# Will this change to a Trainium2 kernel pass its check?

The kernel runs 3 model parts in a row (pythia, phi, minicpm) on the 8 cores of one Trainium2 chip. It is written with Tile and Bass and kept as a source tree under src/, which a build step joins into one file. The check builds it, runs it in the instruction-level simulator with the race detector on, and compares the outputs with a reference. The source before the change passes.

## The change

~~~diff
--- a/src/common/packer.py
+++ b/src/common/packer.py
@@ -1,5 +1,5 @@
 from random import Random
-SEED, ROUNDS, TRIES, MORE = 120, 12, 4000, 4000
+SEED, ROUNDS, TRIES, MORE = 113, 12, 4000, 4000
 class Bundle:
     def __init__(self, slots):
         self.slots, self.first, self.last = slots, slots[0].first, slots[0].last
--- a/src/minicpm/config.py
+++ b/src/minicpm/config.py
@@ -31,7 +31,7 @@
 ROW_END = ROW_SIN + 32
 WARM = dict(
     THIN2=(2, 1), THIN4=(4, 1), THIN6=(6, 1),
-    TAIL=(3, 1), BEFORE_FETCH=(5, 8), MIX=(2, 7), X2=(0, 14), ACTIVATION=(2, 4), SHARES=(0, 6),
+    TAIL=(3, 1), BEFORE_FETCH=(5, 8), MIX=(2, 10), X2=(0, 20), ACTIVATION=(2, 4), SHARES=(0, 6),
 )
 def input_shard_spec():
     return {
--- a/src/minicpm/plan.py
+++ b/src/minicpm/plan.py
@@ -36,7 +36,8 @@
     hold(AHEAD, SCORES, sel4=[B, BL], sel=[B, BL, 64], gcb=[P, C]),
     hold(AHEAD, CONTEXT, idp=[P, 2, H]),
     hold(AHEAD, SCORES, F32, mask=[B, CORES], cm=[B, KV], sm=[B, ROT], m7=[B, 2]),
-    hold(AHEAD, FFN, ones=[P, P], s4=[P, B]),
+    hold(CACHE, FFN, ones=[P, P]),
+    hold(AHEAD, FFN, s4=[P, B]),
     hold(GIVEN, FFN, gmt=[P, KT_D]),
     hold(AHEAD, FFN, F32, mhalf=[P, BL]),
     hold(AHEAD, FRONT, wukt=[HE, HL, 2, P]),
--- a/src/minicpm/queries.py
+++ b/src/minicpm/queries.py
@@ -7,11 +7,12 @@
 )
 from src.minicpm.exchanges import send_new_latent, send_queries
 from src.minicpm.keys import new_latent_rows, rot_evacuations, rot_transposes
+def first_constants(env):
+    env.dve.memset(env.ones[:], 1.0)
 def constants(env):
     env.pool.memset(env.qr[:], 0.0)
     env.pool.memset(env.qe[:], 0.0)
     env.pool.memset(env.cm[:], 1.0)
-    env.dve.memset(env.ones[:], 1.0)
     env.dve.memset(env.mhalf[:], -0.5)
     for row in (ROW_COS, ROW_SIN):
         copy(env.dve, env.rows[:, row + 16 : row + 32], env.rows[:, row : row + 16])
--- a/src/schedule.py
+++ b/src/schedule.py
@@ -90,6 +90,7 @@
     stream.run("minicpm_cache_loads", minicpm_loads.cache_loads(three))
     one.rows[3].store(one, ROW)
     stream.run("minicpm_w_uv", minicpm_loads.w_uv(three))
+    minicpm_queries.first_constants(three)
     phi_down.first_tile(two)
     store_behind(one, one.rows[2], exchange.triggers[-1])
     enter("phi.last")
~~~

## Review

The change moves the ones memset earlier, gives ones a new hold scope, reseeds the packer and lengthens two warm-up entries. Where in src/ are ones, the CACHE scope, MIX, X2 and SEED set and used?

~~~text
$ grep -rnE '\bones\b|\bCACHE\b|\bAHEAD\b|\bSEED\b|"MIX"|"X2"|\bMIX\b|\bX2\b|WARM' src
src/common/packer.py:2:SEED, ROUNDS, TRIES, MORE = 120, 12, 4000, 4000
src/common/packer.py:103:    for seed in range(SEED, SEED + ROUNDS):
src/common/vectors.py:22:def row_to_all_by_pe(env, acc, row, ones):
src/common/vectors.py:23:    env.mm(acc, ones[0:1, :], row, start=True)
src/minicpm/mix.py:4:from src.minicpm.config import B, CORES, HE, HL, KT_D, NL, WARM
src/minicpm/mix.py:58:    warm_bank(env, *WARM["BEFORE_FETCH"])
src/minicpm/mix.py:61:    warm_bank(env, *WARM["MIX"])
src/minicpm/mix.py:70:    warm_bank(env, *WARM["X2"])
src/minicpm/queries.py:14:    env.dve.memset(env.ones[:], 1.0)
src/minicpm/queries.py:27:    row_to_all_by_pe(env, _rows_everywhere(env), env.rows[:, 0:ROW_END], env.ones)
src/minicpm/queries.py:29:        env.mm(cols[64:96, n : n + 1], env.rows[:, row : row + 32], env.ones[0:1, 0:1])
src/minicpm/config.py:32:WARM = dict(
src/minicpm/config.py:34:    TAIL=(3, 1), BEFORE_FETCH=(5, 8), MIX=(2, 7), X2=(0, 14), ACTIVATION=(2, 4), SHARES=(0, 6),
src/minicpm/plan.py:7:GIVEN, EARLY, CACHE, AHEAD, FRONT, TRAVEL, SCORES, CONTEXT, MIX, FFN = (
src/minicpm/plan.py:19:    hold(EARLY, MIX, xs=[B, NL]),
src/minicpm/plan.py:22:    stream(EARLY, AHEAD, wuk=[P, 2, HL * HE]),
src/minicpm/plan.py:26:    stream(CACHE, SCORES, rot1=[P, 32, ROT]),
src/minicpm/plan.py:28:    stream(CACHE, CONTEXT, **{f"lat{i}": [P, ST, C] for i in range(1, BL)}),
src/minicpm/plan.py:29:    stream(CACHE, MIX, wuv=[P, 2, H, HE]),
src/minicpm/plan.py:30:    stream(AHEAD, MIX, wo=[P, 4, 5, NL]),
src/minicpm/plan.py:34:    hold(AHEAD, FRONT, rope=[P, ROT]),
src/minicpm/plan.py:35:    hold(AHEAD, FRONT, F32, cs=[P, 2], nsin=[P, 1]),
src/minicpm/plan.py:36:    hold(AHEAD, SCORES, sel4=[B, BL], sel=[B, BL, 64], gcb=[P, C]),
src/minicpm/plan.py:37:    hold(AHEAD, CONTEXT, idp=[P, 2, H]),
src/minicpm/plan.py:38:    hold(AHEAD, SCORES, F32, mask=[B, CORES], cm=[B, KV], sm=[B, ROT], m7=[B, 2]),
src/minicpm/plan.py:39:    hold(AHEAD, FFN, ones=[P, P], s4=[P, B]),
src/minicpm/plan.py:41:    hold(AHEAD, FFN, F32, mhalf=[P, BL]),
src/minicpm/plan.py:42:    hold(AHEAD, FRONT, wukt=[HE, HL, 2, P]),
src/minicpm/plan.py:46:    hold(AHEAD, SCORES, qe=[P, 2, BL, 64], qr=[P, BL, 64]),
src/minicpm/plan.py:48:    hold(GIVEN, MIX, mrecv=[P, 640]),
src/minicpm/plan.py:63:    hold(CONTEXT, MIX, ctxt=[P, 2, BL, H]),
src/minicpm/plan.py:64:    hold(MIX, MIX, mixt=[P, 5, 4, B]),
src/minicpm/plan.py:65:    hold(MIX, MIX, late=True, mixrow=[P, 640]),
src/minicpm/plan.py:66:    hold(MIX, FFN, part=[P, NL], x2s=[B, KT_D, B]),
src/minicpm/plan.py:71:    banks(AHEAD, AHEAD, vectors=5, w_uk_turned=(7, 2)),
src/minicpm/plan.py:79:    banks(MIX, MIX, mixed=(0, 1, 2), mix_turned=(7, 0, 1, 3, 4), w_o=(2, 6), x2_turned=(3, 4)),
src/minicpm/plan.py:81:    banks(MIX, MIX, rows_before=(1, 2)),
src/minicpm/plan.py:82:    banks(MIX, FFN, gate_up=5, out=6),
src/minicpm/attention.py:6:from src.minicpm.config import B, C, CORES, H, HL, ROW, SCALE, WARM
src/minicpm/attention.py:101:    warm_bank(env, *WARM["THIN4"])
(48 lines in all)
~~~

The grep showed ones held at src/minicpm/plan.py line 39 in AHEAD, and a CACHE stage in line 7; MIX and X2 warm-ups run in src/minicpm/mix.py lines 61 and 70. What do the plan's stages, holds and banks look like?

~~~text
$ cat -n src/minicpm/plan.py | sed -n '1,80p'
1	from src.common.arena import banks, by_cut, each, hold, stream
2	from src.common.base import F32, P
3	from src.minicpm.config import (
4	    B, BL, C, CORES, D, FIRST_WG, FIRST_WQ, FL, H, HE, HL, HQ, KT_D, KT_F, KV, NB, NL, REM, ROT, ROW, ROW_END, ST, WD_CHUNKS,
5	    WG_CHUNKS, WQ_CHUNKS,
6	)
7	GIVEN, EARLY, CACHE, AHEAD, FRONT, TRAVEL, SCORES, CONTEXT, MIX, FFN = (
8	    "phi.qk", "phi.v", "phi.down", "phi.last",
9	    "minicpm.queries", "minicpm.travel", "minicpm.scores", "minicpm.context", "minicpm.mix", "minicpm.ffn",
10	)
11	def w_q(n0, n1):
12	    return dict(list(by_cut("wq", WQ_CHUNKS, lambda n: [P, n * HL * HQ + 32]).items())[n0:n1])
13	def w_gate_up(n0, n1):
14	    return dict(list(by_cut("wg", WG_CHUNKS, lambda n: [P, 2, n, FL]).items())[n0:n1])
15	def pairs(**shapes):
16	    return {k: v for name, shape in shapes.items() for k, v in each(name, [shape] * 2).items()}
17	PLAN = [
18	    hold(GIVEN, FFN, x=[B, D]),
19	    hold(EARLY, MIX, xs=[B, NL]),
20	    stream(GIVEN, FRONT, gat=[P, KT_D], rows=[1, ROW_END]),
21	    stream(EARLY, FRONT, wkv=[P, KT_D, KV]),
22	    stream(EARLY, AHEAD, wuk=[P, 2, HL * HE]),
23	    stream(GIVEN, FRONT, **w_q(0, FIRST_WQ)),
24	    stream(EARLY, FRONT, **w_q(FIRST_WQ, len(WQ_CHUNKS))),
25	    stream(EARLY, SCORES, rot0=[P, 32, ROT]),
26	    stream(CACHE, SCORES, rot1=[P, 32, ROT]),
27	    stream(EARLY, CONTEXT, lat0=[P, ST, C]),
28	    stream(CACHE, CONTEXT, **{f"lat{i}": [P, ST, C] for i in range(1, BL)}),
29	    stream(CACHE, MIX, wuv=[P, 2, H, HE]),
30	    stream(AHEAD, MIX, wo=[P, 4, 5, NL]),
31	    stream(FRONT, FFN, **w_gate_up(0, FIRST_WG)),
32	    stream(TRAVEL, FFN, **w_gate_up(FIRST_WG, len(WG_CHUNKS) - 1)),
33	    stream(SCORES, FFN, **w_gate_up(len(WG_CHUNKS) - 1, len(WG_CHUNKS))),
34	    hold(AHEAD, FRONT, rope=[P, ROT]),
35	    hold(AHEAD, FRONT, F32, cs=[P, 2], nsin=[P, 1]),
36	    hold(AHEAD, SCORES, sel4=[B, BL], sel=[B, BL, 64], gcb=[P, C]),
37	    hold(AHEAD, CONTEXT, idp=[P, 2, H]),
38	    hold(AHEAD, SCORES, F32, mask=[B, CORES], cm=[B, KV], sm=[B, ROT], m7=[B, 2]),
39	    hold(AHEAD, FFN, ones=[P, P], s4=[P, B]),
40	    hold(GIVEN, FFN, gmt=[P, KT_D]),
41	    hold(AHEAD, FFN, F32, mhalf=[P, BL]),
42	    hold(AHEAD, FRONT, wukt=[HE, HL, 2, P]),
43	    hold(FRONT, FRONT, xt=[P, KT_D, B], qt=[HQ, HL * B], junk=[B, D]),
44	    hold(FRONT, FRONT, F32, ssum=[B, 1], ra=[B, 1], rab=[B, HQ], rat=[HQ, B]),
45	    hold(FRONT, SCORES, late=True, qsend=[B, HL * ROW], kvsend=[B, KV]),
46	    hold(AHEAD, SCORES, qe=[P, 2, BL, 64], qr=[P, BL, 64]),
47	    hold(GIVEN, SCORES, qrecv=[B, HL * ROW], kvrecv=[B, KV]),
48	    hold(GIVEN, MIX, mrecv=[P, 640]),
49	    hold(GIVEN, FFN, x2t=[P, KT_D, B], precv=[P, CORES, NB]),
50	    hold(FRONT, SCORES, rott=[P, BL * 4, P]),
51	    hold(TRAVEL, SCORES, kt0=[P, ST, P, 2]),
52	    hold(SCORES, SCORES, **{f"kt{i}": [P, ST, P, 2] for i in range(1, BL)}),
53	    hold(FRONT, SCORES, dexp=[B, CORES, KV]),
54	    hold(FRONT, SCORES, F32, nrow=[B, KV], nturn=[B, ROT]),
55	    hold(SCORES, SCORES, squares=[P, C], ncol=[P, 2, 6]),
56	    hold(SCORES, SCORES, F32, ssq=[P, 2], rst=[P, 2]),
57	    hold(SCORES, CONTEXT, nlat=[P, 2, C + ROT]),
58	    hold(SCORES, CONTEXT, F32, snew=[P, 2]),
59	    hold(SCORES, CONTEXT, pm=[P, 8, P, 2]),
60	    hold(CONTEXT, CONTEXT, **pairs(ptw=[P, 2, 8, H, 2], dg=[P, 2, H])),
61	    hold(SCORES, CONTEXT, F32, **pairs(mx=[P, 4], m4=[P, 1], nb=[P, 1], sums=[P, 5])),
62	    hold(CONTEXT, CONTEXT, F32, **pairs(total=[P, 1], rs=[P, 1], rsb=[P, 2, H])),
63	    hold(CONTEXT, MIX, ctxt=[P, 2, BL, H]),
64	    hold(MIX, MIX, mixt=[P, 5, 4, B]),
65	    hold(MIX, MIX, late=True, mixrow=[P, 640]),
66	    hold(MIX, FFN, part=[P, NL], x2s=[B, KT_D, B]),
67	    stream(CONTEXT, FFN, wdr=[REM, D], **by_cut("wd", WD_CHUNKS, lambda n: [P, n, D]), wdl0=[P, D // 2], wdl1=[P, D // 2]),
68	    hold(FFN, FFN, F32, gz=[P, 224], r2=[P, 1]),
69	    hold(FFN, FFN, h2t=[P, KT_D, B], sq2=[P, KT_D, B], sqs=[P, B], hid=[P, 224], hidt=[P, KT_F, B], hidr=[REM, B]),
70	    hold(FFN, FFN, psend=[P, CORES, NB], fin=[P, NB]),
71	    banks(AHEAD, AHEAD, vectors=5, w_uk_turned=(7, 2)),
72	    banks(FRONT, FRONT, x_turned=(0, 1), q=6, rms=7, latent=2, absorbed=(0, 1), rotated=7),
73	    banks(FRONT, FRONT, rope_turned=(5, 4)),
74	    banks(TRAVEL, SCORES, early_turned=(2, 6, 0, 1, 3, 4, 2, 6)),
75	    banks(SCORES, SCORES, lat_turned=(4, 5, 6, 7)),
76	    banks(SCORES, SCORES, newest=(6, 7), newest_turned=4, newest_scores=4, q_turned=(5, 0, 1)),
77	    banks(SCORES, CONTEXT, scores0=(0, 1, 2, 3), scores1=(4, 5, 6, 7)),
78	    banks(CONTEXT, CONTEXT, weights0=(0, 1, 2, 3), weights1=(1, 3, 4, 5, 1, 3), context=(0, 2), spread=(2, 6)),
79	    banks(MIX, MIX, mixed=(0, 1, 2), mix_turned=(7, 0, 1, 3, 4), w_o=(2, 6), x2_turned=(3, 4)),
80	    banks(TRAVEL, TRAVEL, first_rows=(7, 4)),
~~~

The plan gave holds as (first stage, last stage) with ones at line 39 in phi.last. What stands around the insertion point in src/schedule.py and where does phi.down begin?

~~~text
$ cat -n src/schedule.py | sed -n '80,150p'
80	    buffers = phi_exchanges.buffers(two) + minicpm_exchanges.buffers(three)
81	    exchange.open(Block(phi_exchanges.NAMES + minicpm_exchanges.NAMES, buffers, sent=0))
82	    minicpm_queries.query_padding(three, minicpm_loads.FIRST_CHUNKS)
83	    stream.run("minicpm_first_loads", minicpm_loads.first_loads(three))
84	    phi_qkv.run_qk(two)
85	    enter("phi.v")
86	    minicpm_queries.query_padding(three, minicpm_loads.LATE_CHUNKS)
87	    stream.run("minicpm_early_loads", minicpm_loads.early_loads(three))
88	    phi_qkv.run_v(two)
89	    enter("phi.down")
90	    stream.run("minicpm_cache_loads", minicpm_loads.cache_loads(three))
91	    one.rows[3].store(one, ROW)
92	    stream.run("minicpm_w_uv", minicpm_loads.w_uv(three))
93	    phi_down.first_tile(two)
94	    store_behind(one, one.rows[2], exchange.triggers[-1])
95	    enter("phi.last")
96	    minicpm_queries.ahead(three)
97	    phi_down.fold_matrices(two)
98	    phi_down.run_before(two, lambda rows: hand_to_minicpm(two, three, rows))
99	def hand_to_minicpm(two, three, rows):
100	    arrived = hand_over(two, "next", three.x[:], rows.unsqueeze(1), own=(two.pool, three.xs[:].unsqueeze(1)))
101	    three.stream.run("minicpm_w_o", minicpm_loads.w_o(three), two.exchange.mark())
102	    two.exchange.store(two.sp, two.rank(two.sp), two.out[0 : three.x.shape[0], :], three.x[:], row=ROW)
103	    return arrived
104	def store_behind(env, rows, sent):
105	    env.stream.wait(sent)
106	    rows.store(env, ROW)
107	def store_phi(two):
108	    two.stream.wait(two.exchange.mark())
109	    for rows in two.rows:
110	        rows.store(two)
111	def run_minicpm(program, one, two, three):
112	    enter, exchange, stream = program.arena.enter, program.exchange, program.stream
113	    enter("minicpm.queries")
114	    three.by_hand()
115	    gate_up = minicpm_loads.gate_up(three)
116	    stream.run("minicpm_gate_up_load0", gate_up([0]))
117	    arrived = minicpm_queries.run(three)
118	    enter("minicpm.travel")
119	    stream.run("minicpm_gate_up_load1", gate_up([1, 2]), arrived)
120	    banks = [three.ps[n] for n in phi_plan.BEHIND_BANKS]
121	    phi_down.run_behind(two, banks, minicpm_mix.two_banks(three, "first_rows"))
122	    minicpm_keys.early_latents(three, 0)
123	    enter("minicpm.scores")
124	    stream.run("minicpm_gate_up_load3", gate_up([3]))
125	    minicpm_attention.run_scores(three, lambda: phi_down.add_residual(two, 1, two.pool))
126	    enter("minicpm.context")
127	    down = minicpm_loads.down_loads(three)
128	    minicpm_attention.run_context(three)
129	    enter("minicpm.mix")
130	    minicpm_mix.run(
131	        three,
132	        lambda: phi_down.send_second_tile(two),
133	        lambda accs: phi_down.finish_tile(two, 1, accs),
134	        lambda arrived: stream.run("minicpm_first_down_loads", down[:2], arrived),
135	        lambda: stream.run("minicpm_down_loads", down[2:], exchange.mark()),
136	    )
137	    enter("minicpm.ffn")
138	    minicpm_ffn.run(three, lambda: store_phi(two))
~~~

The grep showed the packer's seed loop at src/common/packer.py line 103. How does the search score a layout?

~~~text
$ cat -n src/common/packer.py | sed -n '1,80p'
1	from random import Random
2	SEED, ROUNDS, TRIES, MORE = 120, 12, 4000, 4000
3	class Bundle:
4	    def __init__(self, slots):
5	        self.slots, self.first, self.last = slots, slots[0].first, slots[0].last
6	        self.size, self.name = sum(s.size for s in slots), slots[0].name
7	        self.late, self.loaded = slots[0].late, slots[0].loaded
8	    def settle(self, at):
9	        for slot in self.slots:
10	            slot.offset, at = at, at + slot.size
11	def bundles(slots, small=2048, most=5120):
12	    groups = {}
13	    for s in sorted(slots, key=lambda s: s.name):
14	        groups.setdefault((s.first, s.last, s.late, s.loaded) if s.size <= small else s, []).append(s)
15	    for group in groups.values():
16	        part = []
17	        for slot in group:
18	            if part and sum(s.size for s in part) + slot.size > most:
19	                yield Bundle(part)
20	                part = []
21	            part.append(slot)
22	        yield Bundle(part)
23	def _cost(a, b, careful):
24	    first, second = (a, b) if a.last < b.first else (b, a)
25	    gap = second.first - first.last
26	    if min(first.last, second.first) < careful - 1 or gap > 2:
27	        return 0
28	    return (0, 8, 4)[gap] if first.late else (0, 3, 1)[gap] if second.loaded else int(gap == 1)
29	LOW, HIGH, CHEAP = range(3)
30	class Layout:
31	    def __init__(self, parts, room, careful):
32	        meets = lambda a, b: a.first <= b.last and b.first <= a.last
33	        self.parts, self.room, self.size, n = parts, room, [b.size for b in parts], range(len(parts))
34	        self.meeting = [[j for j in n if j != i and meets(parts[i], parts[j])] for i in n]
35	        near = [[(j, _cost(parts[i], parts[j], careful)) for j in n if not meets(parts[i], parts[j])] for i in n]
36	        self.near = [[(j, w) for j, w in mine if w] for mine in near]
37	        self.later = [[(j, w) for j, w in mine if j > i] for i, mine in enumerate(self.near)]
38	    def lay(self, order, at, start, policy):
39	        room, size, placed = self.room, self.size, [False] * len(self.size)
40	        for i in order[:start]:
41	            placed[i] = True
42	        for i in order[start:]:
43	            want, free, low = size[i], [], 0
44	            for a, b in sorted((at[j], at[j] + size[j]) for j in self.meeting[i] if placed[j]):
45	                if low + want <= a:
46	                    free += [low, a - want]
47	                low = max(low, b)
48	            if low + want <= room:
49	                free += [low, room - want]
50	            at[i], placed[i] = self.choose(i, free, at, placed, policy[i]) if free else low, True
51	    def choose(self, i, free, at, placed, policy):
52	        if policy == LOW:
53	            return min(free)
54	        if policy == HIGH:
55	            return max(free)
56	        size = self.size
57	        near = [(at[j], at[j] + size[j], w) for j, w in self.near[i] if placed[j]]
58	        return min(free, key=lambda x: (sum(w for a, b, w in near if a < x + size[i] and x < b), x))
59	    def judge(self, at):
60	        size, room, cost, pairs = self.size, self.room, 0, []
61	        for i, mine in enumerate(self.later):
62	            x, y = at[i], at[i] + size[i]
63	            for j, w in mine:
64	                if at[j] < y and x < at[j] + size[j]:
65	                    cost += w
66	                    pairs.append((i, j, w))
67	        return (sum(max(0, x + s - room) for x, s in zip(at, size)), cost), pairs
68	def search(layout, order, random):
69	    n, left = len(order), TRIES
70	    at, policy = [0] * n, [LOW] * n
71	    layout.lay(order, at, 0, policy)
72	    score, pairs = layout.judge(at)
73	    while left > 0:
74	        left -= 1
75	        beyond = [i for i in order if at[i] + layout.size[i] > layout.room]
76	        if not beyond and pairs and random.random() < 0.8:
77	            beyond = random.choices(pairs, [w for _, _, w in pairs])[0][:2]
78	        one = random.choice(beyond or order)
79	        tried, new, kinds, i, move = list(order), list(at), policy, order.index(one), random.random()
80	        if move < 0.2 and not score[0]:
~~~

The new call lands after stream.run minicpm_w_uv in phi.down, after line 92. Packing scores a layout by overflow beyond room first, then by a cost: src/common/packer.py adds a weight for slots that share bytes though their stage spans do not meet, set by the stage gap and by late and loaded (lines 23-28 and 59-67). What does the arena check?

~~~text
$ cat -n src/common/arena.py | sed -n '1,80p'
1	from math import prod
2	from src.common.base import BF16, F32, P, STAGES
3	from src.common.packer import pack
4	SBUF_BYTES = 212832
5	CAREFUL = "phi.up"
6	ALIGN = 32
7	N_BANKS = 8
8	BANK = 2048
9	SIZE = {BF16: 2}
10	class Stay:
11	    def __init__(self, name, first, last):
12	        self.name, self.first, self.last = name, STAGES.index(first), STAGES.index(last)
13	    def meets(self, other):
14	        return self.first <= other.last and other.first <= self.last
15	    def check(self, name, stage):
16	        assert self.first <= stage <= self.last, f"{name} has no place in {STAGES[stage]}"
17	class Slot(Stay):
18	    def __init__(self, name, shape, dtype, first, last, bufs, late, loaded):
19	        super().__init__(name, first, last)
20	        self.shape, self.dtype, self.bufs, self.late, self.loaded = shape, dtype, bufs, late, loaded
21	        self.offset, self.made, self.tile = 0, 0, None
22	    @property
23	    def step(self):
24	        return -(-prod(self.shape[1:]) * SIZE.get(self.dtype, 4) // ALIGN) * ALIGN
25	    @property
26	    def size(self):
27	        return self.step * self.bufs
28	    @property
29	    def end(self):
30	        return self.offset + self.size
31	class Banks(Stay):
32	    def __init__(self, name, first, last, numbers):
33	        super().__init__(name, first, last)
34	        self.numbers, self.taken = numbers if isinstance(numbers, tuple) else (numbers,), 0
35	        assert all(0 <= n < N_BANKS for n in self.numbers), name
36	    def next(self):
37	        self.taken += 1
38	        return self.numbers[(self.taken - 1) % len(self.numbers)]
39	    def of(self, i):
40	        self.taken += 1
41	        return self.numbers[i]
42	def hold(first, last, /, dtype=BF16, bufs=1, late=False, loaded=False, **shapes):
43	    return [Slot(name, shape, dtype, first, last, bufs, late, loaded) for name, shape in shapes.items()]
44	def stream(first, last, /, **shapes):
45	    return hold(first, last, loaded=True, **shapes)
46	def banks(first, last, /, **numbers):
47	    return [Banks(name, first, last, n) for name, n in numbers.items()]
48	def each(name, shapes):
49	    return {f"{name}{i}": shape for i, shape in enumerate(shapes)}
50	def by_cut(name, cuts, shape):
51	    return each(name, (shape(k1 - k0) for k0, k1 in cuts))
52	def find_cut(cuts, k):
53	    return next((i, k - k0) for i, (k0, k1) in enumerate(cuts) if k0 <= k < k1)
54	class Arena:
55	    def __init__(self, stack, tc, plans):
56	        stays = [(f"{layer}.{s.name}", s) for layer, plan in plans.items() for part in plan for s in part]
57	        self.slots = {name: s for name, s in stays if isinstance(s, Slot)}
58	        self.banks = {name: s for name, s in stays if isinstance(s, Banks)}
59	        assert len(self.slots) + len(self.banks) == len(stays), "a plan has a name twice"
60	        beyond, _ = pack(self.slots.values(), SBUF_BYTES, STAGES.index(CAREFUL))
61	        assert not beyond, f"{beyond} bytes have no place: {self.usage()}"
62	        self.sbuf = stack.enter_context(tc.sbuf_pool(name="arena", bufs=1))
63	        self.psum = stack.enter_context(tc.psum_pool(name="banks", bufs=1))
64	        self.stage = 0
65	    def enter(self, stage):
66	        assert STAGES.index(stage) >= self.stage, f"{stage} is over"
67	        self.stage = STAGES.index(stage)
68	    def make(self, name):
69	        s = self.slots[name]
70	        s.check(name, self.stage)
71	        offset = s.offset + s.made % s.bufs * s.step
72	        s.made += 1
73	        return self.sbuf.tile(s.shape, s.dtype, name=name.replace(".", "_"), offset=offset)
74	    def tile(self, name):
75	        s = self.slots.get(name)
76	        if s is None:
77	            assert name + "0" in self.slots, f"no plan has {name}"
78	            return [self.tile(f"{name}{i}") for i in range(len(self.slots)) if f"{name}{i}" in self.slots]
79	        if s.tile is None:
80	            s.tile = self.make(name)
~~~

The grep showed the ones memset at src/minicpm/queries.py line 14 and reads at lines 27 and 29. What else runs in constants around the ones memset?

~~~text
$ cat -n src/minicpm/queries.py | sed -n '1,75p'
1	from src.common.base import ACT, ALU, AX, BF16, F32, P
2	from src.common.evacuate import copy
3	from src.common.norm import inverse_root, row_squares
4	from src.common.vectors import row_to_all_by_pe
5	from src.minicpm.config import (
6	    B, BL, C, CORES, D, EPS, H, HE, HL, HQ, KT_D, KV, ROT, ROW, ROW_COS, ROW_END, ROW_GC, ROW_SIN, WQ_CHUNKS,
7	)
8	from src.minicpm.exchanges import send_new_latent, send_queries
9	from src.minicpm.keys import new_latent_rows, rot_evacuations, rot_transposes
10	def constants(env):
11	    env.pool.memset(env.qr[:], 0.0)
12	    env.pool.memset(env.qe[:], 0.0)
13	    env.pool.memset(env.cm[:], 1.0)
14	    env.dve.memset(env.ones[:], 1.0)
15	    env.dve.memset(env.mhalf[:], -0.5)
16	    for row in (ROW_COS, ROW_SIN):
17	        copy(env.dve, env.rows[:, row + 16 : row + 32], env.rows[:, row : row + 16])
18	def query_padding(env, chunks):
19	    for i in chunks:
20	        a, b = WQ_CHUNKS[i]
21	        env.pool.memset(env.numbered("wq", i)[:, (b - a) * HL * HQ :], 0.0)
22	def _rows_everywhere(env):
23	    return env.vectors[:, 16 : 16 + ROW_END]
24	def rope_constants(env):
25	    dve, ident = env.dve, env.ident
26	    cols = env.vectors = env.bank("vectors", [P, 512])
27	    row_to_all_by_pe(env, _rows_everywhere(env), env.rows[:, 0:ROW_END], env.ones)
28	    for n, row in enumerate((ROW_COS, ROW_SIN)):
29	        env.mm(cols[64:96, n : n + 1], env.rows[:, row : row + 32], env.ones[0:1, 0:1])
30	    dve.tensor_copy(env.cs[64:96, :], cols[64:96, 0:2])
31	    q = slice(64, 96)
32	    cos, sin = env.cs[q, 0:1], env.cs[q, 1:2]
33	    dve.tensor_scalar(env.nsin[q, :], sin, -1.0, None, ALU.mult)
34	    dve.tensor_scalar(env.rope[q, :], ident[q, 64:96], cos, None, ALU.mult)
35	    dve.scalar_tensor_tensor(env.rope[q, 0:16], ident[q, 80:96], env.nsin[q, :], env.rope[q, 0:16], ALU.mult, ALU.add)
36	    dve.scalar_tensor_tensor(env.rope[q, 16:32], ident[q, 64:80], sin, env.rope[q, 16:32], ALU.mult, ALU.add)
37	def new_latent_constants(env):
38	    dve, ident = env.dve, env.ident
39	    small = ident[0:B, 0:B].rearrange("p (r i) -> p r i", i=BL)
40	    dve.tensor_reduce(env.mask[:], small, AX.X, ALU.add)
41	    with env.nc.allow_low_precision("sums of one-hot rows are exact"):
42	        dve.tensor_reduce(env.sel4[:], small.rearrange("p r i -> p i r"), AX.X, ALU.add)
43	    dve.tensor_copy(env.sel[:], env.sel4[:].unsqueeze(2).to_broadcast([B, BL, 64]))
44	    rows = _rows_everywhere(env)
45	    cos, sin = rows[0:B, ROW_COS : ROW_COS + ROT], rows[0:B, ROW_SIN : ROW_SIN + ROT]
46	    m7 = env.mask[:, CORES - 1 : CORES]
47	    dve.tensor_scalar(env.m7[:, 0:1], m7, -1.0, None, ALU.mult)
48	    dve.tensor_scalar(env.cm[:, KV - ROT :], cos, -1.0, m7, ALU.add, ALU.mult)
49	    dve.tensor_scalar(env.cm[:, KV - ROT :], env.cm[:, KV - ROT :], 1.0, None, ALU.add)
50	    dve.tensor_scalar(env.sm[:, 0:16], sin[:, 0:16], env.m7[:, 0:1], None, ALU.mult)
51	    dve.tensor_scalar(env.sm[:, 16:32], sin[:, 0:16], m7, None, ALU.mult)
52	    dve.tensor_copy(env.gcb[:], rows[:, ROW_GC : ROW_GC + C])
53	    dve.tensor_copy(env.idp[:], ident[:].rearrange("p (s m) -> p s m", s=2)[:, :, 0:H])
54	def late_constants(env):
55	    with env.nc.allow_low_precision("sums of one-hot rows are exact"):
56	        env.dve.tensor_reduce(env.s4[:], env.ident[:].rearrange("p (g b) -> p b g", g=4), AX.X, ALU.add)
57	def transpose_x(env):
58	    for half in range(2):
59	        out = env.whole16("x_turned", half)[:, 0 : 10 * B].rearrange("p (t b) -> p t b", b=B)
60	        tiles = slice(10 * half, 10 * half + 10)
61	        for t in range(10):
62	            env.tr(out[:, t, :], env.x[:, 10 * half + t :: KT_D], env.ident[0:B, 0:B])
63	        gain = env.gat[:, tiles].unsqueeze(2).to_broadcast([P, 10, B])
64	        env.dve.tensor_tensor(env.xt[:, tiles, :], out, gain, ALU.mult)
65	def rms_of_x(env):
66	    inverse_root(env, env.ra[:], env.ssum[:], D, EPS, env.mhalf)
67	    copy(env.dve, env.rab[:], env.ra[:].to_broadcast([B, HQ]))
68	def rms_to_columns(env):
69	    out = env.whole("rms")[0:HQ, 0:B]
70	    env.tr(out, env.rab[:], env.identf[0:B, 0:B])
71	    copy(env.dve, env.rat[:], out)
72	def project_new_latent(env):
73	    down = env.whole("latent")[0:B, 0:KV]
74	    for t in range(KT_D):
75	        env.mm(down, env.xt[:, t, :], env.wkv[:, t, :], start=t == 0)
~~~

Hazards: ones and other slots may move with the seed, so tenant order and remote receive buffers may change; ones in phi.down may wait on older tenants; longer warm-ups in banks 2 and 0; overflow beyond room asserts. The definition of phi's stages matters for who lies under the new ones place in phi.down. What are phi's holds and their last stages?

~~~text
$ cat -n src/phi/plan.py | sed -n '1,80p'
1	from src.common.arena import banks, by_cut, each, hold, stream
2	from src.common.base import F32, N_CORES, P
3	from src.phi.config import (
4	    CHUNKS, CW, D, DC, E, EARLY_QKS, FIRST_CUTS, FIRST_PART, FL, HEAD, HL, JT, KC, KD, KS, MID_CUT, MID_DOWNS, NL, NORM_CUT, ROT, ROWS,
5	    T, TT, TW, UP_CUTS, UP_DOWNS,
6	)
7	FIRST, EARLY, LATE, BEFORE, UP, MID, NORM, QK, V, DOWN, LAST = (
8	    "pythia.up", "pythia.down", "pythia.late", "pythia.last",
9	    "phi.up", "phi.mid", "phi.norm", "phi.qk", "phi.v", "phi.down", "phi.last",
10	)
11	TAIL, TRAVEL, SCORES, SUMMED, STORED = (
12	    "minicpm.queries", "minicpm.travel", "minicpm.scores", "minicpm.mix", "minicpm.ffn",
13	)
14	def w_up(n0, n1):
15	    return dict(list(by_cut("wup", UP_CUTS, lambda n: [P, n, FL]).items())[n0:n1])
16	def some(name, first, end, shape):
17	    return {f"{name}{i}": shape for i in range(first, end)}
18	def both_parts(stage, name, first, end):
19	    return [
20	        stream(stage, LAST, **some(f"{name}_a", first, end, [P, FIRST_PART * CW])),
21	        stream(stage, TRAVEL, **some(f"{name}_b", first, end, [P, D - FIRST_PART * CW])),
22	    ]
23	BEHIND_BANKS = (3, 5)
24	PLAN = [
25	    stream(FIRST, UP, **w_up(0, FIRST_CUTS)),
26	    hold(EARLY, BEFORE, gain_bias=[2 * KS, DC]),
27	    hold(EARLY, MID, late=True, x=[P, TT, D]),
28	    stream(EARLY, UP, **w_up(FIRST_CUTS, MID_CUT)),
29	    stream(EARLY, MID, **w_up(MID_CUT, NORM_CUT)),
30	    stream(EARLY, NORM, **w_up(NORM_CUT, len(UP_CUTS))),
31	    stream(EARLY, QK, **some("wqk", 0, EARLY_QKS, [P, 2, KC, NL])),
32	    stream(LATE, QK, **some("wqk", EARLY_QKS, KS, [P, 2, KC, NL])),
33	    hold(EARLY, NORM, late=True, cos=[P, TT, ROT], sin=[P, TT, ROT], bup=[P, JT]),
34	    hold(EARLY, UP, F32, stats=[P, TT, KS * 6], eps=[P, 1]),
35	    hold(LATE, NORM, xg0=[P, KC, TT, P + 2]),
36	    hold(LATE, NORM, F32, gbf=[P, KD, 2]),
37	    hold(EARLY, V, F32, mask=[P, P]),
38	    hold(LATE, UP, F32, mv=[P, TT, 2], s32=[P, 2, TT]),
39	    hold(LATE, UP, parts0=[P, 2, TT], parts1=[P, 2, TT]),
40	    hold(BEFORE, NORM, late=True, biases=[1, len(ROWS), NL]),
41	    hold(UP, NORM, late=True, bout=[P, 2, NL]),
42	    hold(UP, NORM, xg1=[P, KD - KC, TT, P + 2]),
43	    hold(UP, NORM, F32, scaled=[P, KC, T]),
44	    hold(UP, NORM, F32, 2, shifts=[P, KC, T]),
45	    hold(UP, V, F32, cos2=[P, TT, 2, ROT], sin2=[P, TT, 2, ROT], spread=[P, 2, T], bupf=[P, JT]),
46	    hold(UP, V, bqkv=[P, 3, NL]),
47	    hold(UP, DOWN, xres=[P, TT, NL]),
48	    hold(UP, DOWN, F32, bsum=[P, NL]),
49	    stream(BEFORE, V, **each("wv", [[P, KC, NL]] * KS)),
50	    hold(NORM, V, F32, saved=[P, JT, TT, P + 2]),
51	    hold(UP, V, hT=[P, KD, T]),
52	    *both_parts(BEFORE, "wdown", 0, UP_DOWNS),
53	    *both_parts(MID, "wdown", UP_DOWNS, MID_DOWNS),
54	    *both_parts(NORM, "wdown", MID_DOWNS, JT),
55	    *both_parts(NORM, "wo", 0, 3),
56	    hold(QK, V, qk=[P, TT, 2 * HL, E], qkT=[E, 2 * HL, T]),
57	    hold(QK, V, F32, qk_full=[P, 2, NL], rot_a=[P, 2 * HL, 2 * ROT], rot_b=[P, 2 * HL, 2 * ROT]),
58	    hold(QK, V, F32, neg=[P, TT, HL], up_bias=[P, JT]),
59	    hold(QK, DOWN, F32, sums=[P, TT, HL]),
60	    hold(QK, DOWN, p0=[P, HL, P], p1=[P, HL, T], v=[P, TT, NL]),
61	    hold(QK, TRAVEL, hid=[P, JT, T]),
62	    hold(QK, LAST, recvh=[HEAD, N_CORES, NL]),
63	    hold(QK, TRAVEL, recv0=[P, D]),
64	    hold(QK, SUMMED, recv1=[P, D]),
65	    hold(LAST, SUMMED, select0=[P, 32], select1=[P, 32]),
66	    hold(DOWN, DOWN, pT=[P, HL, 3 * P], mix=[P, TT, 3 * P], mixT0=[P, 3, P]),
67	    hold(DOWN, TRAVEL, mixT1=[P, 3, P]),
68	    hold(DOWN, DOWN, F32, inverse=[P, TT, HL]),
69	    hold(DOWN, TRAVEL, late=True, partial0=[P, D]),
70	    hold(LAST, SUMMED, partial1=[P, D]),
71	    hold(DOWN, DOWN, F32, total0=[P, NL]),
72	    hold(DOWN, SCORES, F32, late=True, total1=[P, NL]),
73	    hold(LAST, TRAVEL, late=True, head=[HEAD, NL]),
74	    hold(LAST, LAST, F32, two=[HEAD, 2, NL]),
75	    hold(TRAVEL, SCORES, late=True, mine0=[P, TW]),
76	    hold(SUMMED, STORED, late=True, mine1=[P, TW]),
77	    banks(BEFORE, BEFORE, gains=5),
78	    banks(BEFORE, UP, turned=(6, 7)),
79	    banks(UP, UP, up=(0, 1, 2, 3, 4, 5), spread=7),
80	    banks(QK, QK, qk=(6, 0)),
~~~

The phi plan showed its stages, with hid and the _b chunks kept to minicpm.travel. How does phi/down.py order its work in first_tile?

~~~text
$ cat -n src/phi/down.py | sed -n '1,80p'
1	from concourse import bass
2	from src.common.base import ALU, AX
3	from src.common.evacuate import add, copy
4	from src.common.partials import sum_cores
5	from src.common.pipeline import copied
6	from src.common.vectors import add_to_residual
7	from src.common.weave import Woven
8	from src.phi.attention import mix_values, transpose_p, turn_mix
9	from src.phi.config import BEFORE, BEHIND, CHUNKS, CW, FIRST_PART, JT, N_CORES, NL, P, REST, RUNS, SHARED, TOKS, TT, TW
10	from src.phi.exchanges import scatter_head, scatter_tokens, send_rows
11	def weight(env, name, j, c):
12	    part, c = ("a", c) if c < FIRST_PART else ("b", c - FIRST_PART)
13	    return env.numbered(f"{name}_{part}", j)[:, c * CW : (c + 1) * CW]
14	def weights(env, part):
15	    return [*(env.numbered(f"wdown_{part}", j) for j in range(JT)), *(env.numbered(f"wo_{part}", j) for j in range(3))]
16	def hidden_products(env, acc, tt, c, j0, j1, **ends):
17	    tokens = slice(tt * P, (tt + 1) * P)
18	    for j in range(j0, j1):
19	        start, stop = ends.get("first") == j, ends.get("last") == j
20	        last = env.pe.matmul(acc, env.hid[:, j, tokens], weight(env, "wdown", j, c), start=start, stop=stop)
21	    return last
22	def mix_products(env, acc, tt, c, stop=False):
23	    for j in range(2):
24	        mix = env.numbered("mixT", tt)[:, j, :]
25	        last = env.pe.matmul(acc, mix, weight(env, "wo", j, c), start=False, stop=stop and j == 1)
26	    return last
27	def rest_products(env, tt, accs, start):
28	    for n, (acc, c) in enumerate(accs):
29	        rows = slice(n * REST, (n + 1) * REST)
30	        env.pe.matmul(acc, env.numbered("mixT", tt)[rows, 2, :], weight(env, "wo", 2, c)[rows], start=start, stop=False)
31	def first_tile(env):
32	    acc = [env.bank("sums0", [P, CW]) for _ in range(CHUNKS)]
33	    steps = [(j, c) for j in range(JT) for c in range(CHUNKS)]
34	    mlp = Woven([lambda j=j, c=c: hidden_products(env, acc[c][:], 0, c, j, j + 1, first=0) for j, c in steps]).run
35	    mlp(8)
36	    transpose_p(env, 0)
37	    mlp(3)
38	    transpose_p(env, 1)
39	    mlp(4)
40	    mix_values(env, 0)
41	    mlp(2)
42	    mix_values(env, 1)
43	    prepare_residual(env)
44	    env.rank(env.dve)
45	    mlp(5)
46	    turn_mix(env, 0)
47	    mlp(4)
48	    turn_mix(env, 1)
49	    mlp()
50	    partial = env.numbered("partial", 0)
51	    for c0, c1 in SHARED:
52	        rest_products(env, 0, [(acc[c][:], c) for c in range(c0, c1)], start=False)
53	        for c in range(c0, c1):
54	            mix_products(env, acc[c][:], 0, c, stop=True)
55	            copy(env.act if c % 2 else env.dve, chunk(partial, c), acc[c][:])
56	    add_residual(env, 0, env.dve)
57	    scatter_head(env, partial)
58	def chunk(tile, c):
59	    return tile[:, c * CW : (c + 1) * CW]
60	def second_tile(env, c0, c1, banks=None):
61	    tt, chunks, part = 1, range(c0, c1), "a" if c1 <= FIRST_PART else "b"
62	    partial, banks = env.numbered("partial", 1), banks or [env.bank("sums1", [P, CW]) for _ in chunks]
63	    def step(n):
64	        c, acc = chunks[n], banks[n][:]
65	        def fill():
66	            if n == 0:
67	                rest_products(env, tt, [(bank[:], c) for bank, c in zip(banks, chunks)], start=True)
68	            mix_products(env, acc, tt, c)
69	            return hidden_products(env, acc, tt, c, 0, JT, last=JT - 1)
70	        return copied(env, fill, acc, chunk(partial, c), [banks[n]])
71	    steps = [step(n) for n in range(len(chunks))]
72	    finished = [env.hid, env.numbered("mixT", tt), partial, *weights(env, part)]
73	    env.pipeline.run(steps, len(steps), [env.act], finished, name=f"phi_down_{c0}")
74	def prepare_residual(env):
75	    for tt in range(TT):
76	        add_to_residual(env, env.total[tt][:], env.xres[:, tt, :], env.bsum[:])
77	def sum_head(env):
78	    sum_cores(env.dve, env.head[:], env.recvh[:], None, env.two[:], env.exchange.arrivals_only)
79	def fold_matrices(env):
80	    for tt, tok in enumerate(TOKS):
~~~

sum_head at src/phi/down.py line 78 reads recvh with arrivals_only. Which lines of src/ use arrivals_only, pipeline.run and env.ones?

~~~text
$ grep -rnE 'arrivals_only|pipeline\.run|env\.ones|no_wait|scatter_columns|scatter_head|gather_columns|send_rows\(|def send_|finished =' src
src/pythia/sums.py:1:from src.common.exchange import Block, scatter_columns
src/pythia/sums.py:25:    scatter_columns(env.exchange, f"sum{i}", here, part(env, n).rearrange("p s c n -> p s (c n)"), arrive=False)
src/pythia/sums.py:29:    sum_cores(env.dve, env.numbered("mine", i)[:], env.groups[i][:], env.xres[:, i], env.two, env.exchange.arrivals_only)
src/pythia/down.py:36:        finished = [env.parts[n]] * (c == c1 - 1) + [bank] * (k >= end - 4)
src/pythia/down.py:43:        env.pipeline.run(steps, 4, [env.act], through_with, name=f"pythia_down{first}")
src/pythia/up.py:26:    env.pipeline.run([step(f) for f in todo], 4, [env.act], [env.bup, *env.wup, env.hmT], name="pythia_up")
src/common/handover.py:3:from src.common.exchange import gather_columns
src/common/handover.py:7:    return gather_columns(env.exchange, name, x, mine, 1)
src/common/order.py:5:def no_wait(tc, inst, others, reason):
src/common/exchange.py:4:from src.common.order import no_wait, wait_for
src/common/exchange.py:97:    def arrivals_only(self, reader):
src/common/exchange.py:98:        return no_wait(self.tc, reader, self.triggers, "the arrivals cover the data")
src/common/exchange.py:101:def scatter_columns(exchange, name, recv, mine, arrive=True):
src/common/exchange.py:110:def gather_columns(exchange, name, recv, mine, runs):
src/phi/down.py:10:from src.phi.exchanges import scatter_head, scatter_tokens, send_rows
src/phi/down.py:57:    scatter_head(env, partial)
src/phi/down.py:72:    finished = [env.hid, env.numbered("mixT", tt), partial, *weights(env, part)]
src/phi/down.py:73:    env.pipeline.run(steps, len(steps), [env.act], finished, name=f"phi_down_{c0}")
src/phi/down.py:78:    sum_cores(env.dve, env.head[:], env.recvh[:], None, env.two[:], env.exchange.arrivals_only)
src/phi/down.py:93:            env.exchange.arrivals_only(env.mm(acc[32 * g : 32 * g + 32, :], select, part, start=True))
src/phi/down.py:96:    send_rows(env, tt)
src/phi/down.py:109:def send_second_tile(env):
src/phi/exchanges.py:1:from src.common.exchange import scatter_columns, scatter_rows
src/phi/exchanges.py:8:def scatter_head(env, partial):
src/phi/exchanges.py:10:    scatter_columns(env.exchange, "head", env.recvh[:], mine)
src/phi/exchanges.py:15:def send_rows(env, tt):
src/minicpm/queries.py:14:    env.dve.memset(env.ones[:], 1.0)
src/minicpm/queries.py:27:    row_to_all_by_pe(env, _rows_everywhere(env), env.rows[:, 0:ROW_END], env.ones)
src/minicpm/queries.py:29:        env.mm(cols[64:96, n : n + 1], env.rows[:, row : row + 32], env.ones[0:1, 0:1])
src/minicpm/exchanges.py:2:from src.common.exchange import gather_rows, scatter_columns, scatter_rows
src/minicpm/exchanges.py:7:def send_new_latent(env):
src/minicpm/exchanges.py:9:def send_queries(env):
src/minicpm/exchanges.py:11:def send_mix(env):
src/minicpm/exchanges.py:13:def send_x2(env):
src/minicpm/exchanges.py:16:def send_partial(env):
src/minicpm/exchanges.py:17:    scatter_columns(env.exchange, "shares", env.precv[:], env.psend[:])
src/minicpm/exchanges.py:18:def send_out(env):
src/minicpm/ffn.py:29:        env.mm(acc[32 * g : 32 * g + 32, :], env.sqs[:], env.ones[:, 0:1], start=True)
src/minicpm/keys.py:39:    finished = [env.numbered("kt", i), env.numbered("lat", i), env.identf, *banks[0], *banks[1]]
src/minicpm/keys.py:40:    env.pipeline.run([step(0), step(1)], 2, [env.dve, env.act], finished, name=f"early_latents{i}")
~~~

arrivals_only hands its reader and self.triggers to no_wait (src/common/exchange.py line 98), for the reason that the arrivals cover the data; whether a moved layout makes this a hazard is open. Which writes and reads stand around sum_head, in fold_matrices and run_before?

~~~text
$ cat -n src/phi/down.py | sed -n '77,140p'
77	def sum_head(env):
78	    sum_cores(env.dve, env.head[:], env.recvh[:], None, env.two[:], env.exchange.arrivals_only)
79	def fold_matrices(env):
80	    for tt, tok in enumerate(TOKS):
81	        select, rows = env.numbered("select", tt), tok * N_CORES
82	        env.dve.memset(select[:], 0.0)
83	        with env.nc.allow_low_precision("sums of one-hot rows are exact"):
84	            same = env.ident[0:rows, 0:rows].rearrange("p (r t) -> p t r", t=tok)
85	            env.dve.tensor_reduce(out=select[0:rows, 0:tok], in_=same, axis=AX.X, op=ALU.add)
86	def finish_tile(env, tt, accs):
87	    rows, mine, at = TOKS[tt] * N_CORES, env.numbered("mine", tt), 0
88	    recv, select = (env.numbered(name, tt)[0:rows] for name in ("recv", "select"))
89	    for acc in accs:
90	        end = at + acc.shape[1]
91	        for g in range(RUNS):
92	            part = recv[:, g * TW + at : g * TW + end]
93	            env.exchange.arrivals_only(env.mm(acc[32 * g : 32 * g + 32, :], select, part, start=True))
94	        copy(env.dve, mine[:, at:end], acc)
95	        at = end
96	    send_rows(env, tt)
97	def run_before(env, hand_over):
98	    second_tile(env, *BEFORE[0])
99	    sum_head(env)
100	    arrived = hand_over(env.head[:])
101	    scatter_tokens(env, 0, after=arrived)
102	    second_tile(env, *BEFORE[1])
103	def run_behind(env, banks, accs):
104	    second_tile(env, *BEHIND, banks)
105	    finish_tile(env, 0, accs)
106	def add_residual(env, tt, engine):
107	    own = env.numbered("partial", tt)[:, bass.ds(env.rank(engine) * NL, NL)]
108	    add(engine, own, own, env.numbered("total", tt)[:])
109	def send_second_tile(env):
110	    scatter_tokens(env, 1)
~~~

The receive buffers of phi and minicpm are in the plan from phi.qk, and an arrivals reader goes to no_wait together with self.triggers. What do the sum helpers write through that reader argument?

~~~text
$ cat -n src/common/partials.py | sed -n '1,24p'
1	from src.common.base import N_CORES
2	from src.common.evacuate import add
3	def chunk_of(w, c, chunks):
4	    return w.rearrange("p (s c n) -> p c s n", s=N_CORES, c=chunks)[:, c]
5	def sum_cores(engine, out, recv, start, two, reader=lambda inst: inst, four=None):
6	    a, b = recv[:, 0:4, :] if four is None else four, two[:, :, 0 : recv.shape[2]]
7	    reader(add(engine, a, recv[:, 0:4, :], recv[:, 4:8, :]))
8	    reader(add(engine, b, a[:, 0:2, :], a[:, 2:4, :]))
9	    if start is None:
10	        add(engine, out, b[:, 0, :], b[:, 1, :])
11	    else:
12	        add(engine, b[:, 0, :], b[:, 0, :], b[:, 1, :])
13	        add(engine, out, b[:, 0, :], start)
14	def add_up(env, acc, parts, reader=lambda matmul: matmul, start=False):
15	    for i, part in enumerate(parts):
16	        reader(env.pe.matmul(acc, env.ident[:], part, start=start and i == 0, stop=True, skip_group_check=True))
~~~

Those lines showed sum_cores writing two and the receive tile in place, and finish_tile writing banks; sum_head runs after scatter_head. How a sender's source is released where the block has sent=0 and the fit of seed 113 stay open. The question left is whether the changed kernel passes the check.

## Verdict

1. The change starts the ones slot in phi.down instead of phi.last, sets it after the w_uv loads (src/schedule.py line 92), starts the packer at seed 113 and lengthens two warm-ups.
2. Life of ones: its reads in src/minicpm/queries.py lines 27 and 29 and src/minicpm/ffn.py line 29 come after the new memset, and FFN stays the last stage, so no read finds it unwritten.
3. Blocking: DVE may now wait for an older tenant. By src/phi/plan.py and the packer's meets (line 32), a sharing tenant ends by phi.v, whose work stands earlier in src/schedule.py. A cycle is unlikely, though the library's release rule was not read.
4. Room: ones adds 256 bytes to phi.down. Line 61 of arena.py refuses an overflow. Whether a seed from 113 to 124 fits was not computed: open.
5. Warm-ups: src/minicpm/mix.py lines 61 and 70 warm the same banks 2 and 0 at the same places, only more often.
6. Moved slots: arrivals_only drops orders in src/phi/down.py lines 78 and 93. The written tiles are recvh, two and banks; partial0 lasts to minicpm.travel, so two cannot cover it. Release of sources with sent=0, such as mixrow, was not read: open and the weightiest risk.
7. Nothing read makes a hazard fire; a pass is likely.

Forecast: passes.

## The check

~~~text
tile_stack_pythia_phi_minicpm.py: 50 modules, 2892 lines
Relative error of output 0 in the simulator: 4.097e-03
Relative error of output 1 in the simulator: 6.069e-03
Relative error of output 2 in the simulator: 7.815e-03
1 passed
~~~

## What the pass rests on

The check passed with all three outputs close to the reference, so the open points of the review, the fit and the sources, did not fire. The safety of the early memset rests on the slot being reserved from phi.down on. Does env.ones in src/common/program.py reach the arena's stage check in src/common/arena.py at its first use?

~~~text
$ cat -n src/common/program.py | sed -n '1,60p'
1	from src.common.arena import Arena, find_cut
2	from src.common.base import BF16, F32
3	from src.common.consts import Constants
4	from src.common.exchange import Exchange
5	from src.common.pipeline import Pipeline
6	from src.common.routes import Ranks
7	from src.common.stream import Stream
8	class Program:
9	    def __init__(self, stack, tc, plans):
10	        self.tc = tc
11	        self.arena = Arena(stack, tc, plans)
12	        self.exchange = Exchange(tc)
13	        self.stream = Stream(tc)
14	        self.pipeline = Pipeline(tc)
15	        self.ranks = Ranks()
16	        self.consts = Constants(self.arena, tc.nc)
17	    def layer(self, name, ins, out):
18	        mine = {k.removeprefix(name + "_"): v for k, v in ins.items() if k.startswith(name + "_")}
19	        return Layer(name, self, mine, out)
20	class Layer:
21	    def __init__(self, name, program, ins, out):
22	        self.name, self.program, self.ins, self.out = name, program, ins, out
23	        self.tc, self.nc, self.arena = program.tc, program.tc.nc, program.arena
24	        self.stream, self.exchange, self.pipeline = program.stream, program.exchange, program.pipeline
25	        self.pe, self.act, self.dve = self.nc.tensor, self.nc.scalar, self.nc.vector
26	        self.pool, self.sp = self.nc.gpsimd, self.nc.sync
27	        self.ident, self.identf, self.zeros = program.consts.ident, program.consts.identf, program.consts.zeros
28	    def __getattr__(self, name):
29	        if name.startswith("__") or "arena" not in self.__dict__:
30	            raise AttributeError(name)
31	        return self.arena.tile(f"{self.name}.{name}")
32	    def fresh(self, name):
33	        return self.arena.make(f"{self.name}.{name}")
34	    def numbered(self, name, i):
35	        return self.arena.tile(f"{self.name}.{name}{i}")
36	    def cut(self, name, cuts, k):
37	        i, at = find_cut(cuts, k)
38	        return self.numbered(name, i), at
39	    def bank(self, name, shape, dtype=F32):
40	        return self.arena.bank(f"{self.name}.{name}", shape, dtype)
41	    def by_hand(self):
42	        self.ps = self.arena.every_bank(self.name)
43	    def whole(self, name, i=0):
44	        return self.ps[self.arena.which(f"{self.name}.{name}").of(i)]
45	    def whole16(self, name, i=0):
46	        return self.whole(name, i)[:].bitcast(BF16)
47	    def next_whole(self, name, count):
48	        return [self.ps[self.arena.which(f"{self.name}.{name}").next()] for _ in range(count)]
49	    def engine(self, letter):
50	        return {"v": self.dve, "a": self.act}[letter]
51	    def rank(self, engine):
52	        return self.program.ranks.of(engine)
53	    def mm(self, out, lhsT, rhs, start=False):
54	        return self.pe.matmul(out, lhsT=lhsT, rhs=rhs, start=start, stop=True, skip_group_check=True)
55	    def tr(self, out, in_, ident):
56	        return self.pe.transpose(out, in_, ident)
~~~

The arena's check at src/common/arena.py lines 15 and 16 asserts that a tile is used within its stages. Which lines of src/ now name first_constants and the ones slot, and do the lines stand as the change shows them?

~~~text
$ grep -rnE 'first_constants|ones=|env\.ones' src
src/schedule.py:93:    minicpm_queries.first_constants(three)
src/minicpm/queries.py:10:def first_constants(env):
src/minicpm/queries.py:11:    env.dve.memset(env.ones[:], 1.0)
src/minicpm/queries.py:28:    row_to_all_by_pe(env, _rows_everywhere(env), env.rows[:, 0:ROW_END], env.ones)
src/minicpm/queries.py:30:        env.mm(cols[64:96, n : n + 1], env.rows[:, row : row + 32], env.ones[0:1, 0:1])
src/minicpm/plan.py:39:    hold(CACHE, FFN, ones=[P, P]),
src/minicpm/ffn.py:29:        env.mm(acc[32 * g : 32 * g + 32, :], env.sqs[:], env.ones[:, 0:1], start=True)
~~~

Yes: Layer.__getattr__ at src/common/program.py line 31 passes env.ones to arena.tile, and arena.tile calls make on first use, where s.check runs at line 70 of src/common/arena.py. The call at src/schedule.py line 93 runs in phi.down. How does the build react once ones is reserved only from phi.last?

The first stage CACHE at src/minicpm/plan.py line 39 reserves the bytes of ones from phi.down, so that the packer gives them to no tile that lives in phi.down, such as mixT0 or total0 of phi. The memset at src/schedule.py line 93 runs in that stage. With AHEAD the slot begins at phi.last, the packer may share those bytes with a tile in use, and the stage check in src/common/arena.py lines 15 and 16 should refuse the memset at the build.

~~~diff
--- a/src/minicpm/plan.py
+++ b/src/minicpm/plan.py
@@ -36,7 +36,7 @@
     hold(AHEAD, SCORES, sel4=[B, BL], sel=[B, BL, 64], gcb=[P, C]),
     hold(AHEAD, CONTEXT, idp=[P, 2, H]),
     hold(AHEAD, SCORES, F32, mask=[B, CORES], cm=[B, KV], sm=[B, ROT], m7=[B, 2]),
-    hold(CACHE, FFN, ones=[P, P]),
+    hold(AHEAD, FFN, ones=[P, P]),
     hold(AHEAD, FFN, s4=[P, B]),
     hold(GIVEN, FFN, gmt=[P, KT_D]),
     hold(AHEAD, FFN, F32, mhalf=[P, BL]),
~~~

Likely refused: the build should stop with an AssertionError from src/common/arena.py line 16 saying that minicpm.ones has no place in phi.down, raised from first_constants, and the simulator should not start.

~~~text
tile_stack_pythia_phi_minicpm.py: 50 modules, 2892 lines
src/main.py:9: in tile_stack_pythia_phi_minicpm_kernel
src/schedule.py:37: in schedule__run
src/schedule.py:93: in schedule__run_phi
src/minicpm/queries.py:11: in minicpm_queries__first_constants
src/common/program.py:31: in __getattr__
src/common/arena.py:80: in tile
src/common/arena.py:70: in make
src/common/arena.py:16: in check
E   AssertionError: minicpm.ones has no place in phi.down
1 failed
~~~

## Why

The memset of ones now runs in phi.down, called at src/schedule.py line 93, and src/minicpm/plan.py line 39 starts the ones slot in that same stage through CACHE. The first use of env.ones reaches the stage check at src/common/arena.py lines 15 and 16. The changed kernel passed. With CACHE put back to AHEAD the build stopped there: minicpm.ones has no place in phi.down. That run shows the guard, not what shared bytes would have done, because nothing was simulated. The new packer seed and the longer MIX and X2 warm-ups were not isolated; they passed together with the rest. In these runs ones held when its slot began no later than the stage of its memset, and the build failed when the slot began one stage after it.

Read before the verdict: src/minicpm/plan.py:1-80, src/schedule.py:80-150, src/common/packer.py:1-80, src/common/arena.py:1-80, src/minicpm/queries.py:1-75, src/phi/plan.py:1-80, src/phi/down.py:1-80, src/phi/down.py:77-140, src/common/partials.py:1-24.
